# Will this change to a Trainium2 kernel pass its check?

The kernel runs 3 model parts in a row (jina, sd15, granite350) on the 8 cores of one Trainium2 chip. It is written with Tile and Bass and kept as a source tree under src/, which a build step joins into one file. The check builds it, runs it in the instruction-level simulator with the race detector on, and compares the outputs with a reference. The source before the change passes.

## The change

~~~diff
--- a/src/jina/run.py
+++ b/src/jina/run.py
@@ -122,8 +122,6 @@
     send(k, port["sx"], HALF, first.moves_rows(k))
     finish.residual(k, 2, row[2].ready)
     proj.turned(k, 2, row[2])
-    for t in (1, 2):
-        finish.biased(k, t, gone)
     ffn.gated(k, 1)
     more(memory)
     freed = last(k)
--- a/src/sd15/run.py
+++ b/src/sd15/run.py
@@ -14,6 +14,8 @@
     v = sattend.values(k, (gathered, *s.w_in["wv"]))
     k.stream.hold(port["sv"].gone())
     sloads.take(k, ("wup", "wdown"))
+    for t in (1, 2):
+        finish.biased(k, t, attended)
     qkv.diagonals(k, freed)
     sloads.spread(k, "g_c", "b_c")
     keys.rotation(k)
~~~

## Review

The diff moves the two calls of finish.biased for t in 1 and 2 from src/jina/run.py, where they took gone, to src/sd15/run.py, where they take attended. This read starts at the first hunk: what surrounds the removed loop in src/jina/run.py, what is gone, and what follows before the function ends?

~~~text
$ cat -n src/jina/run.py | sed -n '75,150p'
75	    gloads.cache(k, "k", (1, 2), gone)
76	    gloads.turns(k, gone)
77	    proj.turned(k, 0, row[0])
78	    proj.moments(k, row[1])
79	    proj.root(k, row[1])
80	    apart = {t: proj.norm_apart(k, t, row, lane) for t, lane in ((1, k.pool), (2, k.dve))}
81	    more = lambda stage, n=1: [next(stage, None) for _ in range(n)]
82	    raising = ffn.up(k)
83	    more(raising, 2)
84	    more(apart[1])
85	    more(raising, 2)
86	    j.gm_in, j.bm_in, j.bd_in = (consts.spread_row(k, out, j.w_in[n]) for n, out in (("g_m", j.jg_m), ("b_m", j.jb_m), ("b_down", j.jb_d)))
87	    sloads.spread(k, "g_a", "b_a")
88	    more(apart[1], 2)
89	    finish.biased(k, 0, gone)
90	    more(raising, 3)
91	    more(ffn.down(k, 0), 3)
92	    finish.residual(k, 1, row[1].ready)
93	    k.stream.hold(port["js0"].gone())
94	    sloads.take(k, ("wgate",))
95	    gloads.cache(k, "k", (3,), gone)
96	    sloads.take(k, ("g_c", "b_c", "g_m", "b_m"))
97	    sloads.biases(k)
98	    row[2] = proj.project(k, 2, k.acc.take(k.pe))
99	    proj.moments(k, row[2])
100	    proj.root(k, row[2])
101	    proj.turned(k, 1, row[1], (k.act, k.act))
102	    memory = sattend.memory(k)
103	    more(memory)
104	    own, one, two = finish.rows(k, (0,), (j.jy0,)), ffn.up_apart(k, 1), ffn.up_apart(k, 2)
105	    more(own)
106	    more(one)
107	    more(own)
108	    more(apart[2])
109	    more(own)
110	    more(one, 2)
111	    more(own, 2)
112	    normed = first.normed(k, j.y_in)
113	    more(normed, 2)
114	    more(apart[2])
115	    more(one)
116	    more(normed)
117	    more(apart[2])
118	    more(normed)
119	    projected = last(k)
120	    more(normed)
121	    more(one, 2)
122	    send(k, port["sx"], HALF, first.moves_rows(k))
123	    finish.residual(k, 2, row[2].ready)
124	    proj.turned(k, 2, row[2])
125	    for t in (1, 2):
126	        finish.biased(k, t, gone)
127	    ffn.gated(k, 1)
128	    more(memory)
129	    freed = last(k)
130	    k.nc.scalar.preload_act_table_set(EXP)
131	    w(6)()
132	    return gone, projected, freed, two
~~~

The diff moves the two calls of finish.biased for t in 1 and 2 into src/sd15/run.py. This read covers the second hunk: what are the imports of that file, what is attended there, does finish name the same module, and what stands ahead of the new loop?

~~~text
$ cat -n src/sd15/run.py | sed -n '1,70p'
1	from src.common import norm
2	from src.common.exchange import HALF, ONE, send
3	from src.common.steps import EXP, GELU, hands, last, steps
4	from src.granite import keys, loads as gloads, qkv
5	from src.jina import ffn as jffn, finish
6	from src.sd15 import attend as sattend, ffn as sffn, first, loads as sloads, output
7	def sd15(k, attended, projected, freed, raising):
8	    j, s, port, w = k.j, k.s, k.port, hands(k)
9	    more = lambda n: [next(raising, None) for _ in range(n)]
10	    here = port["sh"].here()
11	    gathered = first.gathered(k, here)
12	    kT = sattend.keys(k, (here, *s.w_in["wk"]))
13	    qT = sattend.queries(k, s.swq, lambda c: s.hT[:, :, c, :], (here, *s.w_in["wq"]))
14	    v = sattend.values(k, (gathered, *s.w_in["wv"]))
15	    k.stream.hold(port["sv"].gone())
16	    sloads.take(k, ("wup", "wdown"))
17	    qkv.diagonals(k, freed)
18	    sloads.spread(k, "g_c", "b_c")
19	    keys.rotation(k)
20	    turn = lambda lane, *which: lambda: keys.turn(k, attended, lane, *which)
21	    low = jffn.down(k, 1)
22	    blocks = (s.skT, s.sv, kT, v), (s.skTo, s.svo, port["sk"].here(), port["sv"].here())
23	    steps(sattend.attend(k, port["srm"], blocks, qT, s.smix, s.srm), None, lambda: (k.nc.scalar.preload_act_table_set(GELU), more(2)))
24	    send(k, port["y0"], ONE, finish.moves_rows(k, 0, j.jy0), (port["srm"].here(),))
25	    sloads.spread(k, "g_m", "b_m")
26	    k.stream.hold(port["srm"].gone())
27	    gloads.cache(k, "k", range(4, 8), attended)
28	    sloads.take(k, ("wco",))
29	    gloads.cache(k, "v", (0, 1), projected)
30	    steps(output.output(k, port["srm"], s.srm, s.swo, "sd15_b_o", s.sx, (s.sg_c, [s.gc_in]), (s.sb_c, [s.bc_in]), (port["sx"].here(), s.w_in["wo"], s.w_in["b_o"]), norm.inverse_root_by_pool),
31	          lambda: qkv.prepare(k, 0, 1, 2), None, lambda: more(4))
32	    k.nc.scalar.preload_act_table_set(EXP)
33	    jffn.gated(k, 2)
34	    raised = ((k.pe.sem, k.pe.n),)
35	    qT = sattend.queries(k, s.swcq, lambda c: s.shT[:, c, :].rearrange("p (q r) -> p q r", q=4), (*s.hT_in, s.w_in["wcq"]))
36	    w(3)()
37	    steps(sattend.attend(k, port["src"], [(s.skTm, s.svm, s.mem_in, s.mem_in)], qT, s.smixc, s.src), None, lambda: (next(low), next(low)))
38	    k.stream.hold(port["src"].gone())
39	    gloads.cache(k, "v", (2, 3), projected)
40	    gloads.ffn(k, "gate", raised)
41	    gloads.cache(k, "v", (4, 5, 6), projected)
42	    last_low = jffn.down(k, 2)
43	    steps(output.output(k, port["src"], s.src, s.swco, "sd15_b_co", s.sx2, (s.sg_m, [s.gm_in]), (s.sb_m, [s.bm_in]), (s.x2_in, s.w_in["wco"], s.w_in["b_co"]), norm.inverse_root),
44	          lambda: (next(low), qkv.prepare(k, 3, 4)), None, None, lambda: (k.nc.scalar.preload_act_table_set(GELU), next(last_low), next(last_low), next(last_low), turn(k.act, 0)()))
45	    parted = (j.downed,)
46	    crossed = last(k)
47	    keys.clear_queries(k, crossed)
48	    steps(sffn.up(k), None, turn(k.dve, 1), turn(k.act, 2), None, turn(k.dve, 3))
49	    k.nc.scalar.preload_act_table_set(EXP)
50	    sffn.down(k)
51	    k.stream.hold(port["srs"].gone())
52	    gloads.ffn(k, "up", raised)
53	    ground = last(k)
54	    qkv.double(k)
55	    own = finish.rows(k, (1, 2), [j.jy12[:, i] for i in range(2)])
56	    next(own)
57	    next(own)
58	    turn(k.dve, 4)()
59	    sffn.turned(k, port["srs"].here())
60	    sffn.roots(k)
61	    sffn.rows(k)
62	    next(own)
63	    turn(k.act, 5)()
64	    turn(k.dve, 6)()
65	    steps(own)
66	    return crossed, turn, ground, projected, parted
~~~

The diff moves a call of biased between two files and changes its argument from gone to attended. This grep over src asks where biased is defined, where else it is called, and where the names gone and attended are set.

~~~text
$ grep -rnE 'biased|attended|\bgone\b|import finish|finish\.' src
src/common/exchange.py:13:    def gone(self):
src/common/exchange.py:33:    k.pool.wait(*(p.gone() for p in k.port.values()))
src/jina/run.py:59:    attended = last(k)
src/jina/run.py:62:    finish.residual(k, 0, row[0].ready)
src/jina/run.py:65:    k.stream.hold(port["jm0"].gone())
src/jina/run.py:67:    k.stream.hold(port["jm1"].gone())
src/jina/run.py:69:    k.stream.hold(port["jm2"].gone())
src/jina/run.py:70:    gone = attended + tuple(port[f"jm{t}"].gone() for t in range(3))
src/jina/run.py:71:    gloads.projection(k, "q", gone)
src/jina/run.py:72:    gloads.cache(k, "k", (0,), gone)
src/jina/run.py:74:        gloads.projection(k, n, gone)
src/jina/run.py:75:    gloads.cache(k, "k", (1, 2), gone)
src/jina/run.py:76:    gloads.turns(k, gone)
src/jina/run.py:89:    finish.biased(k, 0, gone)
src/jina/run.py:92:    finish.residual(k, 1, row[1].ready)
src/jina/run.py:93:    k.stream.hold(port["js0"].gone())
src/jina/run.py:95:    gloads.cache(k, "k", (3,), gone)
src/jina/run.py:104:    own, one, two = finish.rows(k, (0,), (j.jy0,)), ffn.up_apart(k, 1), ffn.up_apart(k, 2)
src/jina/run.py:123:    finish.residual(k, 2, row[2].ready)
src/jina/run.py:126:        finish.biased(k, t, gone)
src/jina/run.py:132:    return gone, projected, freed, two
src/jina/finish.py:13:def biased(k, t, after):
src/sd15/run.py:7:def sd15(k, attended, projected, freed, raising):
src/sd15/run.py:15:    k.stream.hold(port["sv"].gone())
src/sd15/run.py:20:    turn = lambda lane, *which: lambda: keys.turn(k, attended, lane, *which)
src/sd15/run.py:24:    send(k, port["y0"], ONE, finish.moves_rows(k, 0, j.jy0), (port["srm"].here(),))
src/sd15/run.py:26:    k.stream.hold(port["srm"].gone())
src/sd15/run.py:27:    gloads.cache(k, "k", range(4, 8), attended)
src/sd15/run.py:38:    k.stream.hold(port["src"].gone())
src/sd15/run.py:51:    k.stream.hold(port["srs"].gone())
src/sd15/run.py:55:    own = finish.rows(k, (1, 2), [j.jy12[:, i] for i in range(2)])
src/sd15/ffn.py:74:    st.free = (root, k.port["gr"].gone())
src/granite/run.py:4:from src.jina import finish
src/granite/run.py:8:    k.stream.hold(port["y1"].gone())
src/granite/run.py:24:        send(k, port["y00"], ONE, finish.moves_rows(k, 1 + i, k.j.jy12[:, i]), (port["grm"].gone(),))
~~~

The reads showed that jina returns gone first and sd15 takes attended first, so likely the same tuple; sd15 also receives freed, taken at line 129 of src/jina/run.py, after the removed loop. The grep gave biased at src/jina/finish.py:13. Which engine does it run on, which tiles does it read and write, and who reads the result?

~~~text
$ cat -n src/jina/finish.py | sed -n '1,60p'
1	from src.common import norm
2	from src.common.base import ALU
3	from src.common.exchange import SELF, send
4	from src.jina.config import EPS, first
5	BLOCK = 192
6	CUTS = tuple((c, a, b, lo) for c in range(4) for a, b, lo in ((0, 160, 160 * c), (160, 192, 640 + 32 * c)))
7	def residual(k, t, ready):
8	    j = k.j
9	    def moves(me):
10	        q = me // 2
11	        return [(me, j.jx1[32 * q : 32 * q + 32, t, lo : lo + b - a], j.jxr[32 * c : 32 * c + 32, t, a:b], 1) for c, a, b, lo in CUTS]
12	    send(k, k.port[f"xr{t}"], SELF, moves, ready)
13	def biased(k, t, after):
14	    j = k.j
15	    k.pool.wait(k.port[f"xr{t}"].here(), j.bd_in, *after)
16	    j.res_in[t] = k.pool.mark(k.nc.gpsimd.tensor_tensor(out=j.jxrb[:, t], in0=j.jxr[:, t], in1=j.jb_d, op=ALU.add))
17	def rows(k, ts, outs):
18	    j, nc = k.j, k.nc
19	    acc = k.acc.take(k.pe)
20	    k.pe.wait(*(k.port[f"js{t}"].here() for t in ts), k.consts_in)
21	    for i, t in enumerate(ts):
22	        for c, a, b, lo in CUTS:
23	            mm = nc.tensor.matmul(acc.ap[32 * c : 32 * c + 32, 0, BLOCK * i + a : BLOCK * i + b], lhsT=k.stack4, rhs=j.jrs[:, t, lo : lo + b - a], start=True, stop=True)
24	    done = k.pe.mark(mm)
25	    yield
26	    sts = [k.ln_ring.take(k.dve, k.act) for _ in ts]
27	    parts = [(acc.ap[:, 0, BLOCK * i : BLOCK * i + BLOCK],) * 2 + (0, BLOCK) for i in range(len(ts))]
28	    ticks = []
29	    for t, st, (v, *_) in zip(ts, sts, parts):
30	        k.dve.wait(done, j.res_in[t])
31	        ticks.append(norm.block_stats(k, st.ap, v, k.dve.mark(nc.vector.tensor_tensor(out=v, in0=v, in1=j.jxrb[:, t], op=ALU.add))))
32	    yield
33	    done = [norm.block_sums(k, st.ap, tick, acc.ap[:, 1, 2 * i : 2 * i + 2]) for i, (st, tick) in enumerate(zip(sts, ticks))][-1]
34	    yield
35	    k.dve.wait(j.gm_in, j.bm_in)
36	    roots = [norm.inverse_root_by_pool(k, st.ap, norm.block_moments(k, st.ap, acc.ap[:, 1, 2 * i : 2 * i + 2], done), 128, EPS, -1.0) for i, st in enumerate(sts)]
37	    ticks = [norm.centered(k, [part], st.ap, j.jg_m, 128) for part, st in zip(parts, sts)]
38	    yield
39	    for out, part, st, *ready in zip(outs, parts, sts, ticks, roots):
40	        j.y_in, = norm.scaled(k, out, [part], st.ap, ready, j.jb_m, 128)
41	        st.free = (j.y_in,)
42	    acc.free = (j.y_in,)
43	    yield
44	def moves_rows(k, t, out):
45	    def of(me):
46	        at = first(me % 2, t) + 32 * (me // 2)
47	        return [(0, out[32 * c : 32 * c + 32, a:b], k.y0[at : at + 32, lo : lo + b - a], 1) for c, a, b, lo in CUTS]
48	    return of
~~~

In src/sd15/run.py the new loop stands directly ahead of qkv.diagonals(k, freed) at line 17, and freed was recorded by last(k) in src/jina/run.py after the old place of the loop. Which memory does diagonals write, and on which engines, and what does it wait on through freed?

~~~text
$ cat -n src/granite/qkv.py | sed -n '1,60p'
1	from concourse import bass
2	from src.common.base import ACTF, ALU
3	from src.common.blocks import copy, product
4	from src.common.consts import column
5	from src.granite.config import D, E, EPS, HN, KT, N, S, SCALE, XT
6	def inverse_rms(k, st, parts, tick, n):
7	    nc = k.nc
8	    k.act.wait(tick)
9	    for i, (ap, scratch) in enumerate(parts):
10	        inst = nc.scalar.activation(out=scratch, in_=ap, func=ACTF.Square, accum_out=st[:n, i : i + 1])
11	    k.dve.wait(k.act.mark(inst))
12	    k.act.wait(k.dve.mark(nc.vector.scalar_tensor_tensor(out=st[:n, 13:14], in0=st[:n, 0:1], scalar=2.0, in1=st[:n, 1:2], op0=ALU.mult, op1=ALU.add)))
13	    k.act.then(nc.scalar.activation(out=st[:n, 14:15], in_=st[:n, 13:14], func=ACTF.Ln, scale=1.0 / D, bias=EPS))
14	    return k.act.mark(nc.scalar.activation(out=st[:n, 15:16], in_=st[:n, 14:15], func=ACTF.Exp, scale=-0.5))
15	def diagonals(k, after):
16	    g = k.g
17	    k.pool.wait(k.cols_in, k.ident_in, *after)
18	    for i in range(KT):
19	        inst = k.nc.gpsimd.tensor_scalar(out=g.gdiag[:, i, :], in0=k.ident, scalar1=column(k, "granite350_g_a", i), scalar2=None, op0=ALU.mult)
20	    g.diag_in = k.pool.mark(inst)
21	def prepare(k, *which):
22	    nc, g = k.nc, k.g
23	    t1, t2 = g.gtmp[:, 0], g.gtmp[:, 1]
24	    heads = lambda ap: ap.rearrange("p (n e) -> p n e", n=HN)
25	    halves = lambda ap: ap.rearrange("p (n t e) -> p n t e", n=HN, t=2)
26	    for c in which:
27	        mm = k.mm.take(k.pe)
28	        k.pe.wait(g.diag_in, *g.in_["qkv"])
29	        k.dve.wait(k.pe.mark(product(k, mm.ap[:, :384], [(g.gdiag[:, i, :], g.gwqkv[:, i, :]) for i in ((c, c + XT) if c < 3 else (c,))])), g.rot_in, g.diag_in)
30	        w = mm.ap[:, 0:320]
31	        nc.vector.tensor_copy(out=g.gwv[:, c, :], in_=mm.ap[:, 320:384])
32	        nc.vector.tensor_tensor(out=heads(t1), in0=heads(w), in1=g.grot[:, 0].rearrange("p t e -> p (t e)").unsqueeze(1).to_broadcast([128, HN, E]), op=ALU.mult)
33	        for t in range(2):
34	            inst = nc.vector.tensor_tensor(out=halves(t2)[:, :, t, :], in0=halves(w)[:, :, 1 - t, :], in1=g.grot[:, 1, t, :].unsqueeze(1).to_broadcast([128, HN, 32]), op=ALU.mult)
35	        mm.free = (k.dve.then(inst),)
36	        g.turned_in = k.dve.then(nc.vector.tensor_tensor(out=g.gwr[:, c, :, 0:E], in0=heads(t1), in1=heads(t2), op=ALU.add))
37	def double(k):
38	    g = k.g
39	    k.dve.wait(g.turned_in)
40	    g.ready = copy(k, k.dve, g.gwr[:, :, :, E : 2 * E], g.gwr[:, :, :, 0:E])
41	def project(k, arrived):
42	    nc, g = k.nc, k.g
43	    mm = k.mm.take(k.pe)
44	    k.pe.wait(g.ready, arrived)
45	    for n in range(HN):
46	        done = product(k, mm.ap[:, N * n : N * n + N].rearrange("p (q s) -> p q s", q=4), [(g.gwr[:, c, n, :], g.gxT[:, :, c, :]) for c in range(XT)])
47	    done = k.pe.mark(done)
48	    k.dve.wait(arrived)
49	    g.xc_in = k.dve.mark(nc.vector.tensor_copy(out=g.gxc.rearrange("p c (q s) -> p q c s", q=4), in_=g.gxT))
50	    yield
51	    g.new_in = []
52	    for par, lane in enumerate((k.act, k.dve)):
53	        lo = E * par
54	        rows = g.gqb[lo : lo + E].rearrange("p t i c -> p (t i c)")
55	        dst = bass.AP(tensor=rows.tensor, offset=rows.offset + 4 * par, ap=[list(rows.ap[0]), [2048, 2], [136, 16], [1, 4]])
56	        src = mm.ap[lo : lo + E, 0:256].rearrange("p (h t i w) -> p t i h w", h=4, t=2, w=2)[:, :, :, :, par]
57	        key = mm.ap[lo : lo + E, 256:320].rearrange("p (i w) -> p i w", w=2)[:, :, par : par + 1]
58	        lane.wait(done, g.clear_in)
59	        for t in range(2):
60	            one = bass.AP(tensor=dst.tensor, offset=dst.offset + 2048 * t, ap=[list(dst.ap[0]), [136, 16], [1, 4]])
~~~

The lines showed biased on k.pool reading j.jxr and j.jb_d and writing j.jxrb, with diagonals on k.pool next, writing g.gdiag after freed. Hazards opened: tiles sharing bytes with jxr, jxrb or jb_d, and writers guarded through freed. Where are these tiles, and gdiag, declared and used?

~~~text
$ grep -rnE 'jxrb|jxr\b|jb_d|bd_in|gdiag|res_in|freed|grot\b' src
src/jina/plan.py:20:    ("ffn", "jxr", [128, 3, 192], BF), ("tail", "jxrb", [128, 3, 192], F32), ("keep", "jb_d", [128, 192], BF),
src/jina/plan.py:29:    j.res_in = [None] * 3
src/jina/run.py:13:    consts.clear_rows(k, j.jg_a, j.jb_a, j.jg_m, j.jb_m, j.jb_d, s.sg_a, s.sb_a, s.sg_c, s.sb_c, s.sg_m, s.sb_m)
src/jina/run.py:86:    j.gm_in, j.bm_in, j.bd_in = (consts.spread_row(k, out, j.w_in[n]) for n, out in (("g_m", j.jg_m), ("b_m", j.jb_m), ("b_down", j.jb_d)))
src/jina/run.py:129:    freed = last(k)
src/jina/run.py:132:    return gone, projected, freed, two
src/jina/finish.py:11:        return [(me, j.jx1[32 * q : 32 * q + 32, t, lo : lo + b - a], j.jxr[32 * c : 32 * c + 32, t, a:b], 1) for c, a, b, lo in CUTS]
src/jina/finish.py:15:    k.pool.wait(k.port[f"xr{t}"].here(), j.bd_in, *after)
src/jina/finish.py:16:    j.res_in[t] = k.pool.mark(k.nc.gpsimd.tensor_tensor(out=j.jxrb[:, t], in0=j.jxr[:, t], in1=j.jb_d, op=ALU.add))
src/jina/finish.py:30:        k.dve.wait(done, j.res_in[t])
src/jina/finish.py:31:        ticks.append(norm.block_stats(k, st.ap, v, k.dve.mark(nc.vector.tensor_tensor(out=v, in0=v, in1=j.jxrb[:, t], op=ALU.add))))
src/jina/loads.py:44:    for n, out in (("g_m", j.jg_m), ("b_m", j.jb_m), ("b_down", j.jb_d)):
src/sd15/run.py:7:def sd15(k, attended, projected, freed, raising):
src/sd15/run.py:17:    qkv.diagonals(k, freed)
src/granite/plan.py:7:    ("gcache", "gcs", [128, 2, 32], BF), ("gcache", "grot", [128, 2, 2, 32], F32), ("gcache", "gwqkv", [128, KT, 384], BF),
src/granite/plan.py:18:    ("gffn", "gwr", [128, XT, HN, 2 * E], BF), ("gffn", "gwv", [128, XT, E], BF), ("gffn", "gdiag", [128, KT, 128], BF),
src/granite/qkv.py:19:        inst = k.nc.gpsimd.tensor_scalar(out=g.gdiag[:, i, :], in0=k.ident, scalar1=column(k, "granite350_g_a", i), scalar2=None, op0=ALU.mult)
src/granite/qkv.py:29:        k.dve.wait(k.pe.mark(product(k, mm.ap[:, :384], [(g.gdiag[:, i, :], g.gwqkv[:, i, :]) for i in ((c, c + XT) if c < 3 else (c,))])), g.rot_in, g.diag_in)
src/granite/qkv.py:32:        nc.vector.tensor_tensor(out=heads(t1), in0=heads(w), in1=g.grot[:, 0].rearrange("p t e -> p (t e)").unsqueeze(1).to_broadcast([128, HN, E]), op=ALU.mult)
src/granite/qkv.py:34:            inst = nc.vector.tensor_tensor(out=halves(t2)[:, :, t, :], in0=halves(w)[:, :, 1 - t, :], in1=g.grot[:, 1, t, :].unsqueeze(1).to_broadcast([128, HN, 32]), op=ALU.mult)
src/granite/keys.py:21:        nc.vector.tensor_copy(out=g.grot[:, 0, i, :], in_=g.gcs[:, 0, :])
src/granite/keys.py:22:    nc.vector.tensor_scalar(out=g.grot[:, 1, 0, :], in0=g.gcs[:, 1, :], scalar1=-1.0, scalar2=None, op0=ALU.mult)
src/granite/keys.py:23:    g.rot_in = k.dve.mark(nc.vector.tensor_copy(out=g.grot[:, 1, 1, :], in_=g.gcs[:, 1, :]))
~~~

The lines of finish.py did not show where jxr or jxrb lies. This grep asks how addresses in SBUF are given to tiles, by whatever name, and where last and the engine lanes are defined, since freed and attended are built from last(k).

~~~text
$ grep -rnE '[Aa]rena|def last|def hands|class Lane|def mark|def wait|def then|place\(' src
src/schedule.py:3:from src.common.arena import Arena
src/schedule.py:14:        k.arena = Arena(k, stack)
src/schedule.py:16:            k.arena.fill(space, plan)
src/schedule.py:17:        k.arena.banks(k)
src/schedule.py:23:            k.arena.rows(k, i, outs[i].shape)
src/common/section.py:12:    k.arena.named()
src/common/section.py:17:        done[fin, len(k.lanes)] = k.arena.named()
src/common/arena.py:19:class Arena:
src/common/arena.py:23:        stack.enter_context(k.nc.sbuf_tensor("arena", [128, SIZE // 4], F32))
src/common/arena.py:27:    def place(self, space, zone, name, shape, dtype):
src/common/arena.py:43:                self.place(space, zone, name, shape, dtype)
src/common/order.py:3:class Lane:
src/common/order.py:7:    def mark(self, inst):
src/common/order.py:11:    def wait(self, *ticks):
src/common/order.py:18:    def then(self, inst):
src/common/steps.py:7:def last(k):
src/common/steps.py:9:def hands(k):
src/jina/loads.py:42:def last(k):
src/sd15/loads.py:24:        setattr(s, n.replace("_", "") + "_in", spread_row(k, getattr(s, f"s{n}"), s.w_in[n]))
src/build.py:3:The modules import each other as usual, by full path: "from src.common.arena import place", "from src.common import arena".
src/build.py:20:    return SRC.parent / (module.replace(".", "/") + ".py")
src/build.py:47:        self.prefix = "" if name == "src.main" else name.removeprefix("src.").replace(".", "_") + "__"
src/build.py:181:    def place(name):
src/build.py:186:                place(x)
src/build.py:191:            place(name)
src/build.py:195:        where.append((len(out), name.replace(".", "/") + ".py"))
~~~

The grep placed jxr in zone ffn and jxrb in zone tail at src/jina/plan.py:20, gdiag in zone gffn at src/granite/plan.py:18, and the class Arena at src/common/arena.py:19. At which byte offsets do the zones start, which overlap jxr or jxrb, and how does placement proceed within a zone?

~~~text
$ cat -n src/common/arena.py | sed -n '1,60p'
1	from contextlib import ExitStack
2	from concourse import mybir
3	from src.common.base import BF, F32, Space
4	from src.common.order import Ring
5	ZONES = {
6	    "keep": (0, 24320),
7	    "first": (24320, 4608),
8	    "att": (28928, 43200),
9	    "pro": (72128, 16896),
10	    "ffn": (89024, 54336),
11	    "short": (143360, 20736),
12	    "sd": (164096, 47104),
13	    "last": (24320, 4608), "tail": (68608, 3520),
14	    "gcache": (28928, 39680), "gval": (72128, 16896), "gffn": (89024, 54336),
15	    "sact": (143360, 13824), "sfirst": (157184, 6912), "slate": (157184, 6912),
16	    "gturn": (164096, 16512), "gact": (180608, 11200), "gout": (191808, 19200),
17	}
18	SIZE = 212736
19	class Arena:
20	    def __init__(self, k, stack: ExitStack):
21	        self.nc, self.tensors, self.dram = k.nc, [], []
22	        self.base = -(-k.nc.sbuf_base // 32) * 32
23	        stack.enter_context(k.nc.sbuf_tensor("arena", [128, SIZE // 4], F32))
24	        self.used = {z: 0 for z in ZONES}
25	        self.psum = stack.enter_context(k.nc.psum_tensor("banks", [128, 8, 512], F32))
26	        k.tensors["psum"] = self.psum
27	    def place(self, space, zone, name, shape, dtype):
28	        first, size = ZONES[zone]
29	        at = self.used[zone]
30	        n = mybir.dt.size(dtype)
31	        for d in shape[1:]:
32	            n *= d
33	        self.used[zone] = at + -(-n // 32) * 32
34	        assert self.used[zone] <= size, f"zone {zone} is full at {name}: {self.used[zone]}"
35	        t = self.nc.alloc_sbuf_tensor_at(name, list(shape), dtype, offset=self.base + first + at)
36	        self.tensors.append(t)
37	        space.tensors[name] = t
38	    def fill(self, space, plan):
39	        for zone, name, shape, dtype in plan:
40	            if name is None:
41	                self.used[zone] += shape
42	            else:
43	                self.place(space, zone, name, shape, dtype)
44	    def named(self):
45	        names, Space.named = Space.named, set()
46	        return [t[:] for t in [*self.tensors, self.psum, *self.dram] if t.name in names]
47	    def rows(self, k, i, shape):
48	        t = self.nc.dram_tensor(f"rows_{i}", list(shape), BF)
49	        self.dram.append(t)
50	        k.tensors[f"y{i}"] = t
51	    def banks(self, k):
52	        one = Ring(k, "psum", lambda p: [p[:, i, :] for i in range(4)])
53	        k.tr, k.mm = one.part(0, 1), one.part(2, 3)
54	        k.acc = Ring(k, "psum", lambda p: [p[:, 4:6, :], p[:, 6:8, :]])
~~~

The grep printed plan entries of the form zone, name, shape, dtype in src/jina/plan.py:20 and src/granite/plan.py:7 and 18. This grep asks for the whole list of such entries in src, in order, so that the offset of jxr and jxrb and of their neighbours can be summed.

~~~text
$ grep -rnE '\("[a-z0-9_]+", "[A-Za-z0-9_]+", \[' src
src/common/consts.py:5:    ("keep", "zero", [128, 256], BF), ("keep", "ident", [128, 128], BF), ("keep", "quarter", [128, 128], BF),
src/common/consts.py:6:    ("keep", "ones", [128, 128], BF), ("keep", "ones4", [128, 128], BF),
src/common/consts.py:7:    ("keep", "stack4", [128, 32], BF), ("keep", "odd4", [128, 16], BF), ("keep", "odd16", [128, 64], BF), ("keep", "stack16", [64, 16], BF),
src/common/consts.py:8:    ("keep", "spread", [64, 2, 128], BF), ("keep", "flat", [128, 128], BF), ("keep", "cols", [128, 128], F32),
src/common/consts.py:9:    ("keep", "brow0", [128, 768], BF), ("keep", "brow1", [128, 640], BF),
src/common/consts.py:10:    ("keep", "ln", [128, 4, 16], F32), ("keep", "mhalf", [128, 1], F32), ("keep", "blocks", [128, 128], F32),
src/jina/plan.py:5:    ("first", "jrm", [128, 3, 6, 128], BF), ("keep", "jrs", [128, 3, D], BF),
src/jina/plan.py:6:    ("short", "jx_other", [128, 3, D], BF), ("short", "jxT", [128, KT, T], BF),
src/jina/plan.py:7:    ("short", "jwq", [128, KT, 192], BF), ("short", "jwk", [128, KT, 192], BF), ("short", "jwv", [128, KT, 192], BF),
src/jina/plan.py:8:    ("att", "jkT", [128, 2, T], BF), ("att", "jqT", [128, 2, OWN], BF), ("att", "jv", [128, 6, 192], BF),
src/jina/plan.py:9:    ("att", "jposk", [128, T], F32), ("att", "jposq", [128, 3], F32), ("att", "jslope", [128, 4], BF), ("att", "jslopef", [128, 4], F32),
src/jina/plan.py:10:    ("att", "jgap", [128, 3, T], F32), ("att", "jbias", [128, 3, T], F32), ("att", "js", [128, 2, T], F32),
src/jina/plan.py:11:    ("att", "jp", [128, 2, T], BF), ("att", "jpT", [128, 2, 6, 128], BF), ("att", "jst", [128, 4, 4], F32),
src/jina/plan.py:12:    ("att", "jmix", [128, 2, 192], BF), ("att", "jmab", [128, 3, 128], BF), ("att", "jmc", [64, 3, 128], BF),
src/jina/plan.py:13:    ("pro", "jx", [128, 3, D], BF), ("pro", "jwo", [128, 6, D], BF), ("pro", "jg_a", [128, D], BF), ("pro", "jb_a", [128, D], BF),
src/jina/plan.py:14:    ("ffn", "jwgate", [128, KT, 128 * FM], BF), ("ffn", "jwup", [128, KT, 128 * FM], BF), ("ffn", "jwdown", [128, FM, D], BF),
src/jina/plan.py:15:    ("ffn", "jg_m", [128, 192], BF), ("ffn", "jb_m", [128, 192], BF),
src/jina/plan.py:16:    ("ffn", "jx1", [128, 3, D], BF), ("ffn", "jpart", [128, 3, D], BF), ("ffn", "jy0", [128, 192], BF), ("ffn", "jy12", [128, 2, 192], BF),
src/jina/plan.py:17:    ("ffn", "jx1T2", [128, KT, 128], BF), ("ffn", "jhid1", [128, FM, 128], BF), ("ffn", "jhid2", [128, FM, 128], BF), ("ffn", "jgel2", [128, FM, 128], BF),
src/jina/plan.py:18:    ("ffn", "jx1T0", [128, KT, 128], BF), ("ffn", "jx1T1", [128, KT, 128], BF), ("ffn", "jhid0", [128, FM, 128], BF), ("ffn", "jg", [128, 4, 128], F32),
src/jina/plan.py:19:    ("ffn", "jgel1", [128, FM, 128], BF),
src/jina/plan.py:20:    ("ffn", "jxr", [128, 3, 192], BF), ("tail", "jxrb", [128, 3, 192], F32), ("keep", "jb_d", [128, 192], BF),
src/sd15/plan.py:6:    ("keep", "hT", [128, 4, KT, 32], BF), ("keep", "skTo", [E, HEADS, 128], BF), ("keep", "svo", [128, W], BF), ("keep", "sx", [128, D], BF),
src/sd15/plan.py:7:    ("keep", "srm", [128, KT, 128], BF), ("keep", "src", [128, KT, 128], BF), ("keep", "srs", [128, D], BF),
src/sd15/plan.py:8:    ("sd", "swq", [128, KT, W], BF), ("sd", "swk", [128, KT, W], BF), ("sd", "swv", [128, KT, W], BF), ("sd", "swo", [128, KT, D], BF),
src/sd15/plan.py:9:    ("sd", "swcq", [128, KT, W], BF), ("sd", "swco", [128, KT, D], BF),
src/sd15/plan.py:10:    ("sd", "sg_a", [128, 160], BF), ("sd", "sb_a", [128, 160], BF), ("sd", "sg_c", [128, D], BF), ("sd", "sb_c", [128, D], BF),
src/sd15/plan.py:11:    ("sd", "sg_m", [128, D], BF), ("sd", "sb_m", [128, D], BF), ("sd", "skTm", [E, HEADS, R], BF), ("sd", "svm", [128, W], BF),
src/sd15/plan.py:12:    ("sd", "swgate", [128, KT, 128 * FM], BF), ("sd", "swup", [128, KT, 128 * FM], BF), ("sd", "swdown", [128, FM, D], BF),
src/sd15/plan.py:13:    ("sact", "sh0", [128, 160], BF), ("sact", "sh0T", [128, 160], BF), ("sact", "sh", [128, KT, 128], BF), ("sact", "sx2", [128, D], BF), ("sact", "shn", [128, D], BF), ("sact", "shT", [128, KT, 128], BF),
src/sd15/plan.py:14:    ("sact", "sqT", [E, HEADS, 128], BF), ("sact", "skT", [E, HEADS, 128], BF), ("sact", "sv", [128, W], BF), ("sact", "sst", [128, 8], F32),
src/sd15/plan.py:15:    ("sact", "sp", [128, HEADS, T], BF), ("sact", "spT", [128, HEADS * 2, 128], BF), ("sact", "smix", [E, HEADS, 128], BF), ("sact", "smixc", [E, HEADS, 128], BF),
src/sd15/plan.py:16:    ("sfirst", "smem", [128, C], BF), ("sfirst", "swck", [128, 6, W], BF), ("sfirst", "swcv", [128, 6, W], BF), ("sfirst", "smT", [128, 6, R], BF),
src/sd15/plan.py:17:    ("slate", "shid", [128, FM, 128], BF), ("slate", "sg", [128, 3, 128], F32), ("slate", "spart", [128, D], BF),
src/sd15/plan.py:18:    ("slate", "sy", [32, D], BF), ("slate", "soddT", [128, 16 * KT], BF), ("sact", "ssq", [64, D], BF),
src/granite/plan.py:5:    ("keep", "gxT", [128, 4, XT, 16], BF), ("keep", "groot", [128, 2], F32), ("keep", "grm", [128, KT, N], BF), ("keep", "grs", [128, 4, 2, N], BF),
src/granite/plan.py:6:    ("gcache", "gkc", [128, PAIRS, 2, 2 * E], BF), ("gval", "gvc", [128, PAIRS, 2, 2 * E], BF),
src/granite/plan.py:7:    ("gcache", "gcs", [128, 2, 32], BF), ("gcache", "grot", [128, 2, 2, 32], F32), ("gcache", "gwqkv", [128, KT, 384], BF),
src/granite/plan.py:8:    ("gcache", "gkT", [128, PAIRS, S + 2], BF),
src/granite/plan.py:9:    ("gact", "gqb", [128, 2, 16, 128], BF), ("gact", "gxc", [128, XT, N], BF), ("gact", "gvn", [N, E], BF), ("gact", "gvx", [128, 2, 128], BF),
(50 lines in all)
~~~

The lines of src/common/arena.py showed ffn and gffn on the same bytes from 89024, each tile rounded up to 32 bytes, and tail apart from gcache but inside att. The granite entries past line 9 were cut off. Which tiles stand in gffn, what are the sizes FM, KT and D, and with which arguments is sd15 called?

~~~text
$ grep -rnE '"gffn"|"ffn", None|^[A-Z0-9_, ]*\b(FM|KT|XT|HN|D|E|PAIRS)\b[A-Z0-9_, ]* = |\b(sd15|jina)\(' src
src/schedule.py:29:            free = jrun.jina(k, jrun.project(k))
src/schedule.py:30:            crossed, *free = srun.sd15(k, *free)
src/common/arena.py:14:    "gcache": (28928, 39680), "gval": (72128, 16896), "gffn": (89024, 54336),
src/jina/config.py:1:T, D, F = 768, 768, 3072
src/jina/config.py:4:HEADS, E = 3, 64
src/jina/config.py:5:KT = D // 128
src/jina/config.py:7:FM = F // 4 // 128
src/jina/run.py:50:def jina(k, gaps):
src/sd15/config.py:1:T, D, F, R, C = 256, 640, 2560, 128, 768
src/sd15/config.py:4:HEADS, E = 2, 80
src/sd15/config.py:5:KT = D // 128
src/sd15/config.py:6:FM = F // 4 // 128
src/sd15/run.py:7:def sd15(k, attended, projected, freed, raising):
src/granite/config.py:1:B, D, G, E, S, F = 128, 1024, 4, 64, 256, 2048
src/granite/config.py:5:KT = D // 128
src/granite/config.py:7:PAIRS = N // 2
src/granite/config.py:8:FM = F // 4 // 128
src/granite/config.py:9:XT = 5
src/granite/config.py:10:HN = 5
src/granite/plan.py:16:    ("gffn", "gwgate", [128, KT, 128 * FM], BF), ("gffn", "gwup", [128, KT, 128 * FM], BF), ("gffn", None, 2048, None),
src/granite/plan.py:17:    ("gffn", "gwdown", [128, FM, D], BF), ("gffn", None, 18304, None),
src/granite/plan.py:18:    ("gffn", "gwr", [128, XT, HN, 2 * E], BF), ("gffn", "gwv", [128, XT, E], BF), ("gffn", "gdiag", [128, KT, 128], BF),
~~~

With freed taken before the moved loop, diagonals at src/granite/qkv.py:17 no longer waits for the two sums of biased; both run on k.pool. The grep put class Lane at src/common/order.py:3. What do mark, wait and then emit, and does wait or mark order a pool instruction after an earlier one?

~~~text
$ cat -n src/common/order.py | sed -n '1,60p'
1	from copy import copy
2	from src.common.base import BF, Space
3	class Lane:
4	    def __init__(self, k, eng, name):
5	        self.eng, self.sem, self.n, self.seen = eng, k.tc.alloc_semaphore(f"lane_{name}"), 0, {}
6	        self.in_order = name == "pe"
7	    def mark(self, inst):
8	        inst.then_inc(self.sem, 1)
9	        self.n += 1
10	        return self.sem, self.n
11	    def wait(self, *ticks):
12	        for sem, n in ticks:
13	            if self.seen.get(sem.name, 0) < n and not (self.in_order and sem is self.sem):
14	                self.eng.wait_ge(sem, n)
15	                self.seen[sem.name] = n
16	    def knows(self, ticks):
17	        return all(self.seen.get(sem.name, 0) >= n for sem, n in ticks)
18	    def then(self, inst):
19	        tick = self.mark(inst)
20	        self.wait(tick)
21	        return tick
22	class Slot:
23	    def __init__(self, ap):
24	        self.ap, self.free = ap, ()
25	    @property
26	    def bf(self):
27	        return self.ap.bitcast(BF)
28	class Ring:
29	    def __init__(self, space, name, cut=None):
30	        self.tensor = space.tensors[name]
31	        self.slots, self.at = [Slot(ap) for ap in (cut(self.tensor[:]) if cut else [self.tensor[:]])], -1
32	    def part(self, *which):
33	        other = copy(self)
34	        other.slots, other.at = [self.slots[i] for i in which], -1
35	        return other
36	    def take(self, *lanes):
37	        Space.named.add(self.tensor.name)
38	        self.at += 1
39	        slot = self.slots[self.at % len(self.slots)]
40	        assert slot.free is not None, f"{self.tensor.name}: slot {self.at % len(self.slots)} is still in use"
41	        for lane in lanes:
42	            lane.wait(*slot.free)
43	        slot.free = None
44	        return slot
45	def split(n):
46	    return lambda ap: [ap[:, i] for i in range(n)]
~~~

Lane.wait skips the lane's own semaphore just for pe. Offsets inside ffn: jxr 53120 to 54272 and gdiag 51968 to 54016 overlap, so diagonals writes over jxr while biased may still read it. How do the docs say the race detector treats two instructions of one engine, here a write after a read, without a wait?

~~~text
$ grep -rnE '[Rr]ace detector|[Rr]ace.detect|[Ss]ame.engine|one engine|WAR\b|[Ww]rite.after.read|program order|pipelin|own semaphore|detect_race' docs
(library or docs, not printed)
~~~

The docs lines did not settle write after read. The hazards named are the bytes of jxr, the readers of res_in, and the tail zone. This call asks what the check prints for the changed kernel.

## Verdict

1. The change moves biased for t = 1, 2 after last(k) at src/jina/run.py:129, so the ticks in freed no longer cover it. attended is the returned gone (src/schedule.py:29-30), so its own waits are unchanged.
2. Bytes: ffn and gffn both start at 89024 (src/common/arena.py:10,14). With FM = 6 and KT = 6, the tiles ahead of jxr sum to 53120, so jxr is 53120 to 54272; t = 1 starts at 53504, t = 2 at 53888. With granite KT = 8, FM = 4, gdiag is 51968 to 54016; slices 6 and 7 (53504 to 54016) lie on jxr of t = 1 and 2.
3. Before, qkv.diagonals waited on freed, likely including the Pool tick of biased. Now src/granite/qkv.py:17 names cols_in, ident_in and the older freed, so no wait separates the Pool reads of jxr (src/jina/finish.py:16) from the Pool writes of gdiag (qkv.py:19). src/common/order.py:13 treats pe alone as in order.
4. res_in is read in finish.rows(1, 2) at src/sd15/run.py:55, after the new place, so that order holds. PE and DVE in prepare wait for diag_in (qkv.py:28-29), a later Pool tick. The tail zone is written after the same gone.
5. Open: last was not read, nor the detector's rule for a Pool write after read. The unwaited pair weighs most and likely comes out as a race.

Forecast: data race.

## The check

~~~text
tile_stack_jina_sd15_granite350.py: 38 modules, 1774 lines
E   concourse.bass_interp.WorkerRaceCondition: Worker process crashed during simulation: 4 (exit code 1), 6 (exit code 1)
E   Worker 4 raised bass_rust.RaceCondition: Single-core race (core 3)
E   WRITE(timed_kernel/gdiag_240) without proper synchronization with prior op READ(timed_kernel/jxr_156) which is Pool instruction #60, but this WRITE is only synchronized with Pool instructions through #59.
E   Prior Instruction I-5956 :  PL TensorTensor wait:S[port_xr1]>=8 out=[dt.float32@timed_kernel/jxrb_157_set+192:[[576, 128], [1, 192]]] in=[dt.bfloat16@timed_kernel/jxr_156_set+192:[[576, 128], [1, 192]], dt.bfloat16@timed_kernel/jb_d_158_set:[[192, 128], [1, 192]]] op=AluOpType.add  update:S[lane_pool]++1 layer=timed_kernel
E   Current Instruction I-5967 :  PL TensorScalarPtr out=[dt.bfloat16@timed_kernel/gdiag_240_set+768:[[1024, 128], [1, 128]]] in=[dt.bfloat16@timed_kernel/ident_95_set:[[128, 128], [1, 128]], dt.float32@timed_kernel/cols_105_set+92:[[128, 128], [1, 1]]] op0=AluOpType.mult reverse0=False op1=AluOpType.bypass reverse1=False apply_transpose=False is_tensor_scalar_addr=False is_scalar_tensor_tensor=False is_tensor_tensor_scan=False negate_second_output=False  layer=timed_kernel
E   Prior READ AP: PhysicalAccessPattern(ap=[[576, 128], [1, 192]], offset=192, dtype=dt.bfloat16, dynamic_ap_info=None, memref='timed_kernel/jxr_156', memsetref='timed_kernel/jxr_156_set', shape_register=None, bass_ap=None)
E   Current WRITE AP: PhysicalAccessPattern(ap=[[1024, 128], [1, 128]], offset=768, dtype=dt.bfloat16, dynamic_ap_info=None, memref='timed_kernel/gdiag_240', memsetref='timed_kernel/gdiag_240_set', shape_register=None, bass_ap=None)
E   Shadow view of prior READ:888
E   Shadow view of current WRITE:905
E   Prior Instruction Traceback:
E     File "test_sim_stack_jina_sd15_granite350.py", line 1161, in test_tile_stack_jina_sd15_granite350
E       _rtest()
E     File "test_sim_stack_jina_sd15_granite350.py", line 867, in test_tile_stack_jina_sd15_granite350
E       _ret = tile_stack_jina_sd15_granite350_kernel(tc, ins, outs)
E     File "src/main.py:8, in tile_stack_jina_sd15_granite350_kernel
E       schedule__run(tc, ins, outs)
E     File "src/schedule.py:30, in schedule__run
E       crossed, *free = sd15_run__sd15(k, *free)
E     File "src/sd15/run.py:18, in sd15_run__sd15
E       jina_finish__biased(k, t, attended)
E     File "src/jina/finish.py:16, in jina_finish__biased
E       j.res_in[t] = k.pool.mark(k.nc.gpsimd.tensor_tensor(out=j.jxrb[:, t], in0=j.jxr[:, t], in1=j.jb_d, op=common_base__ALU.add))
E   Current Instruction Traceback:
E     File "test_sim_stack_jina_sd15_granite350.py", line 1161, in test_tile_stack_jina_sd15_granite350
E       _rtest()
E     File "test_sim_stack_jina_sd15_granite350.py", line 867, in test_tile_stack_jina_sd15_granite350
E       _ret = tile_stack_jina_sd15_granite350_kernel(tc, ins, outs)
E     File "src/main.py:8, in tile_stack_jina_sd15_granite350_kernel
E       schedule__run(tc, ins, outs)
E     File "src/schedule.py:30, in schedule__run
E       crossed, *free = sd15_run__sd15(k, *free)
E     File "src/sd15/run.py:19, in sd15_run__sd15
E       granite_qkv__diagonals(k, freed)
E     File "src/granite/qkv.py:19, in granite_qkv__diagonals
E       inst = k.nc.gpsimd.tensor_scalar(out=g.gdiag[:, i, :], in0=k.ident, scalar1=common_consts__column(k, "granite350_g_a", i), scalar2=None, op0=common_base__ALU.mult)
E   caused by RuntimeError: in instruction I-5967: OpDebugInfo(OpDebugInfoData { op_name: None, tensorizer_id: None, filename: Some("tile_stack_jina_sd15_granite350.py"), lineno: Some(709), bass_funcname: Some("granite_qkv__diagonals"), kernel_name: Some("test_tile_stack_jina_sd15_granite350:timed_kernel"), 
E   (The other workers' errors are in this exception's `raised`, and on stderr.)
1 failed
~~~

## Finding the cause

The check printed a RaceCondition: the write of gdiag by Pool meets the read of jxr by Pool instruction 60, and the write is ordered through instruction 59. The patch likely needs a Pool tick of biased in that wait. What does last(k), found at src/common/steps.py:7, return for the Pool lane?

~~~text
$ cat -n src/common/steps.py | sed -n '1,30p'
1	from src.common.consts import warm
2	EXP, GELU = "natural_log_exp_and_others", "gelu_apprx_tanh_and_others"
3	def steps(stage, *between):
4	    for i, _ in enumerate(stage):
5	        if i < len(between) and between[i]:
6	            between[i]()
7	def last(k):
8	    return tuple((lane.sem, lane.n) for lane in (k.pe, k.act, k.dve, k.pool))
9	def hands(k):
10	    return lambda n: lambda: warm(k, n)
~~~

The traceback passes through src/schedule.py:30, where sd15 takes what jina returned. A patch that adds a wait in src/sd15/run.py reads j.res_in there. Do jina and sd15 run inside one section with the same k, so that the ticks of biased keep their meaning at the wait?

~~~text
$ cat -n src/schedule.py | sed -n '1,40p'
1	from contextlib import ExitStack
2	from src.common import consts, exchange
3	from src.common.arena import Arena
4	from src.common.base import Kit
5	from src.common.section import deliver, lanes, section
6	from src.common.stream import Stream
7	from src.granite import plan as gplan, run as grun
8	from src.jina import plan as jplan, run as jrun
9	from src.sd15 import plan as splan, run as srun
10	PORTS = "xr0 xr1 xr2 jm0 jm1 jm2 js0 js1 js2 y0 y00 sh sk sv sx srm src srs y1 gx gr grm grs y2".split()
11	def run(tc, ins, outs):
12	    k = Kit(tc, ins, outs)
13	    with ExitStack() as stack:
14	        k.arena = Arena(k, stack)
15	        for space, plan in ((k, consts.PLAN), (k.j, jplan.PLAN), (k.s, splan.PLAN), (k.g, gplan.PLAN)):
16	            k.arena.fill(space, plan)
17	        k.arena.banks(k)
18	        jplan.rings(k)
19	        splan.rings(k)
20	        gplan.rings(k)
21	        consts.rings(k)
22	        for i in range(2):
23	            k.arena.rows(k, i, outs[i].shape)
24	        lanes(k)
25	        k.stream = Stream(k)
26	        exchange.ports(k, PORTS)
27	        with section(k, "layers"):
28	            jrun.start(k)
29	            free = jrun.jina(k, jrun.project(k))
30	            crossed, *free = srun.sd15(k, *free)
31	            grun.attention(k, *free)
32	        for i in range(2):
33	            deliver(k, f"y{i}", (k.port["grm"], k.port["y00"], k.port[f"y{i}"]), getattr(k, f"y{i}"), outs[i])
34	        with section(k, "granite"):
35	            grun.rest(k, crossed)
36	        deliver(k, "y2", (k.port["y2"],), k.g.gyall, outs[2])
~~~

The race message names the changed file src/sd15/run.py, lines 18 and 19. The patch has to copy whole lines from it as it stands now. What are the exact lines around the loop and the call of diagonals in the changed kernel?

~~~text
$ cat -n src/sd15/run.py | sed -n '7,24p'
7	def sd15(k, attended, projected, freed, raising):
8	    j, s, port, w = k.j, k.s, k.port, hands(k)
9	    more = lambda n: [next(raising, None) for _ in range(n)]
10	    here = port["sh"].here()
11	    gathered = first.gathered(k, here)
12	    kT = sattend.keys(k, (here, *s.w_in["wk"]))
13	    qT = sattend.queries(k, s.swq, lambda c: s.hT[:, :, c, :], (here, *s.w_in["wq"]))
14	    v = sattend.values(k, (gathered, *s.w_in["wv"]))
15	    k.stream.hold(port["sv"].gone())
16	    sloads.take(k, ("wup", "wdown"))
17	    for t in (1, 2):
18	        finish.biased(k, t, attended)
19	    qkv.diagonals(k, freed)
20	    sloads.spread(k, "g_c", "b_c")
21	    keys.rotation(k)
22	    turn = lambda lane, *which: lambda: keys.turn(k, attended, lane, *which)
23	    low = jffn.down(k, 1)
24	    blocks = (s.skT, s.sv, kT, v), (s.skTo, s.svo, port["sk"].here(), port["sv"].here())
~~~

The lines answered: last(k) gives the lane counts at the time it is taken, jina and sd15 run in one section, and src/sd15/run.py:17-19 are as printed. The patch adds the Pool tick of the second sum to the wait of diagonals. Does the check then pass?

The message names the Pool write of gdiag at src/granite/qkv.py:19 against the Pool read of jxr for t = 1 at src/jina/finish.py:16, Pool instruction 60, while the write is ordered through 59. Slices 6 and 7 of gdiag lie on the bytes of jxr for t = 1 and 2, as zones ffn and gffn share offset 89024. last(k) at src/common/steps.py:7-8 records lane.n when it is called, in src/jina/run.py. The change moved the two sums from before that call to src/sd15/run.py:17-18, so freed, the wait given to diagonals at line 19, no longer covers their ticks. Lane.wait exempts pe alone from waits on its own semaphore.

~~~diff
--- a/src/sd15/run.py
+++ b/src/sd15/run.py
@@ -16,7 +16,7 @@
     sloads.take(k, ("wup", "wdown"))
     for t in (1, 2):
         finish.biased(k, t, attended)
-    qkv.diagonals(k, freed)
+    qkv.diagonals(k, (*freed, j.res_in[2]))
     sloads.spread(k, "g_c", "b_c")
     keys.rotation(k)
     turn = lambda lane, *which: lambda: keys.turn(k, attended, lane, *which)
~~~

The check likely passes: Pool waits for the tick of the second sum, a count that needs the first sum too, before it writes gdiag. Both sums stay at the later place, and later readers of gdiag wait for diag_in as before.

~~~text
tile_stack_jina_sd15_granite350.py: 38 modules, 1774 lines
Relative error of output 0 in the simulator: 4.874e-03
Relative error of output 1 in the simulator: 7.590e-03
Relative error of output 2 in the simulator: 8.019e-03
1 passed
~~~

## Why

jxr (src/jina/plan.py:20) and gdiag (src/granite/plan.py:18) stand in zones ffn and gffn, which share bytes in src/common/arena.py. finish.biased reads jxr on Pool, and qkv.diagonals writes gdiag on Pool after waiting for freed, which last(k) fills with the lane counts of that moment. The change moved two biased calls behind that moment. The RaceCondition names the gdiag write, ordered through Pool instruction 59, against instruction 60's read of jxr for t = 1; no run isolates the pair for t = 2. Adding j.res_in[2], the second sum's tick, to the wait, with the loop left in its new place, passed.

In these runs the gdiag write held when the newest Pool tick in its wait covered the last biased read of jxr, and failed when that tick predated two such reads.

Read before the verdict: src/jina/run.py:75-150, src/sd15/run.py:1-70, src/jina/finish.py:1-60, src/granite/qkv.py:1-60, src/common/arena.py:1-60, src/common/order.py:1-60.
